# Will this change to a Trainium2 kernel pass its check?

The kernel runs 3 model parts in a row (eva02, sana, gemma270) on the 8 cores of one Trainium2 chip. It is written with Tile and Bass and kept as a source tree under src/, which a build step joins into one file. The check builds it, runs it in the instruction-level simulator with the race detector on, and compares the outputs with a reference. The source before the change passes.

## The change

~~~diff
--- a/src/common/consts.py
+++ b/src/common/consts.py
@@ -26,10 +26,11 @@
     m.const["eye32_at"] = batch.all
 def build(m):
     nc, c = m.nc, m.const
+    m.pool.mark(nc.gpsimd.memset(c["spare"], 0.0))
     for name, value in (("ones", 1.0), ("ones32", 1.0), ("zero", 0.0), ("minus_half", -0.5)):
         c["ones_at"] = m.pool.mark(nc.gpsimd.memset(c[name], value))
     m.pool.wait(c["ones_at"])
-    m.pool.mark(nc.gpsimd.tensor_tensor(c["spare"][:, 0:1], c["ones32"][:, 0:1], c["minus_half"][:, 0:1], OP.pow))
+    m.pool.mark(nc.gpsimd.tensor_tensor(c["spare"][:, 7:8], c["ones32"][:, 0:1], c["minus_half"][:, 0:1], OP.pow))
     hot = c["hot"]
     m.dve.wait(m.dve.mark(nc.vector.memset(hot, 0.0)))
     for i in range(4):
--- a/src/common/exchange.py
+++ b/src/common/exchange.py
@@ -1,4 +1,5 @@
 from concourse.replica_groups import get_cc_xor_peer_info
+from src.common.arena import FP32
 ARMS, CORES = 128, 8
 ENGINES = 8
 def route_to_first(logical):
@@ -41,6 +42,12 @@
         s.wait_ge(there, (s.partition_id() == 0) * total)
         s.clobber_nop([s.lower_ap(whole)])
         m.also[m.sp.mark(s.nop())] = [whole]
+    def probe(self, name, mark):
+        m = self.m
+        i = len(getattr(self, "probes", []))
+        dst = m.sbuf.place(f"probe{i}", [128, 8, 2], FP32, "work", 42496 + 64 * i)
+        self.probes = getattr(self, "probes", []) + [(name, self.spread(f"probe_{name}", dst, m.const["spare"][:, 0:2], [mark], repeat="R p c -> S p R c"))]
+        return self.probes[-1][1]
     def settle(self, *arrivals):
         self.m.pool.wait(*self.sent.values(), *arrivals)
 
--- a/src/eva02/attend.py
+++ b/src/eva02/attend.py
@@ -63,6 +63,7 @@
     peaks.find(m, L, 1, 0, 4)
     peaks.to_row(m, L, 0, 1, 7)
     after_rows()
+    m.pe.wait(m.exchange.probe("rows", L.row_at[0, 1]))
     scores(m, L, 0)
     scores(m, L, 1)
     peaks.find(m, L, 1, 1, 6)
@@ -77,6 +78,7 @@
             scores(m, L, 8)
         elif step == 7:
             scores(m, L, 9)
+            m.pe.wait(m.exchange.probe("head0", L.p_free[step % 3]))
             divide(m, L, 0)
         elif step < 14:
             scores(m, L, step + 2)
--- a/src/eva02/layer.py
+++ b/src/eva02/layer.py
@@ -20,6 +20,7 @@
     norm_in.normalize(m, L, 0)
     norm_in.stats(m, L, range(5, 8))
     norm_in.join(m, L, 1)
+    probe = m.exchange.probe("stats", L.stats_at)
     norm_in.transposes(m, L, 0)
     norm_in.leave(m, L, 0, cols, [act] * 4)
     norm_in.normalize(m, L, 1)
@@ -42,6 +43,8 @@
     m.stream.done("e_qkv", L.v_done)
     L.early_free = [L.v_done]
     rope.combine(m, L, "q", 1)
+    m.pe.wait(probe)
+    m.pe.wait(m.exchange.probe("arm", L.arm_at["q", 1][1]))
     qkv.keep_v(m, L, 1)
 def rest(m, L, cols, rows, with_half):
     marks = project.project(m, L, rows)
--- a/src/schedule.py
+++ b/src/schedule.py
@@ -43,6 +43,7 @@
         for x in (cols, scols, gcols):
             x.clear()
         cols.load(m.act)
+        m.pe.wait(m.exchange.probe("start", m.const["ones_at"]))
         eva02.begin(m, E)
         eva02.fill(m, E)
         tokens.load_own(m, E)
~~~

## Review

The change adds a probe method in src/common/exchange.py that places tiles from offset 42496 and sends "spare" through spread. What do spread, its semaphores and its queue look like in this file?

~~~text
$ cat -n src/common/exchange.py | sed -n '1,70p'
1	from concourse.replica_groups import get_cc_xor_peer_info
2	ARMS, CORES = 128, 8
3	ENGINES = 8
4	def route_to_first(logical):
5	    peer = get_cc_xor_peer_info(logical, logical % CORES)
6	    mask, kept = peer.peer_dma_mask, 0
7	    for bit in range(16):
8	        if mask >> bit & 1 and kept.bit_count() < ENGINES:
9	            kept |= 1 << bit
10	    assert kept.bit_count() == ENGINES
11	    return peer.peer_pid, peer.peer_routing_id, kept
12	class Exchange:
13	    def __init__(self, m):
14	        self.m = m
15	        self.sent = {}
16	    def semaphores(self, name):
17	        return self.m.tc.alloc_semaphore(f"{name}_there"), self.m.tc.alloc_semaphore(f"{name}_here")
18	    def spread(self, name, out, in_, after, **pattern):
19	        m = self.m
20	        there, here = self.semaphores(name)
21	        m.pool.wait(*after)
22	        m.nc.gpsimd.remote_dma_broadcast_einops(out, in_, remote_sem=there, local_sem=here, **pattern)
23	        self.sent[name] = (here, m.nc.gpsimd.remote_dma_broadcast_local_sem_inc, None)
24	        return (there, 16, None)
25	    def to_first(self, name, whole, in_, after):
26	        m, g = self.m, self.m.nc.gpsimd
27	        there, here = self.semaphores(name)
28	        m.pool.wait(*after)
29	        for arm in g.switch_core_id(n=ARMS):
30	            rank = arm.logical % CORES
31	            if rank:
32	                g.remote_dma(whole[rank * 128 : (rank + 1) * 128, :], in_, there, here, *route_to_first(arm.logical))
33	            else:
34	                g.sem_inc(here, ENGINES)
35	        self.sent[name] = (here, ENGINES, None)
36	        m.pool.mark(g.memset(m.const["spare"][:, 6:7], 0.0))
37	        return there
38	    def await_at_first(self, there, whole):
39	        m, s = self.m, self.m.nc.sync
40	        total = (CORES - 1) * ENGINES
41	        s.wait_ge(there, (s.partition_id() == 0) * total)
42	        s.clobber_nop([s.lower_ap(whole)])
43	        m.also[m.sp.mark(s.nop())] = [whole]
44	    def settle(self, *arrivals):
45	        self.m.pool.wait(*self.sent.values(), *arrivals)
~~~

Lines 18 to 24 show that spread waits on the Pool engine, sends, and returns a wait of 16 on a fresh semaphore. Which lines of src place tiles, and which regions and offsets stand near 42496?

~~~text
$ grep -rnE '\.place\(|42496|"work"' src
src/sana/plan.py:8:        w = Shelf(m.sbuf, "s", "work")
src/sana/plan.py:19:        w2 = Shelf(m.sbuf, "s", "work", mark)
src/sana/plan.py:24:        w3 = Shelf(m.sbuf, "s", "work", mark)
src/sana/plan.py:27:        self.shares = m.sbuf.place("s_shares", [128, 8, C.SHARE], FP32, "mail", 2048)
src/sana/plan.py:28:        self.state = m.sbuf.place("s_state", [128, 8 * C.SHARE], BF16, "mail", 2048 + 8 * C.SHARE * 4)
src/schedule.py:33:    consts.place(m, shelf)
src/common/arena.py:12:    "work": END - BASE - 16 * 1024 - SLOT_BYTES * SLOTS - 34816 - MAIL_BYTES,
src/common/arena.py:46:        t = self.sbuf.place(f"{self.prefix}_{name}", shape, dtype, self.region, self.at)
src/common/stream.py:10:        ring = m.sbuf.place("ring", [128, arena.SLOTS, arena.SLOT_BYTES // 2], BF16, "ring", 0)
src/gemma270/plan.py:9:        self.k = s.place("g_k", [128, C.SEQS, C.TILES, 2, 128], BF16, "early", 0)
src/gemma270/plan.py:10:        self.v = s.place("g_v", [128, C.SEQS, C.TILES, 2, 128], BF16, "early", 17408)
src/gemma270/plan.py:11:        w = Shelf(s, "g", "work", 35840)
src/gemma270/plan.py:43:        self.all = s.place("g_all", [128, 8, C.KT, 2], FP32, "mail", 3904)
src/gemma270/plan.py:44:        self.parts = s.place("g_parts", [128, 8, C.KT * C.TOKENS], FP32, "mail", 4256)
src/eva02/plan.py:9:        w = Shelf(s, "e", "work")
src/eva02/plan.py:26:        self.mixT = place("e_mixT", [128, C.TOKENS], BF16, "work", 38368)
src/eva02/plan.py:27:        self.own = place("e_own", [128, C.D], BF16, "work", 40416)
src/eva02/plan.py:29:        f = Shelf(s, "f", "work")
~~~

Apart from the probe's own call in the diff, the spread method's call sites are not yet printed. Which lines of src use spread, spare or settle?

~~~text
$ grep -rnE 'spread\(|spare|settle\(|exchange|alloc_semaphore' src
src/sana/mix.py:6:    return m.exchange.spread("shares", L.shares, L.part, [L.part_at], rearrange="R p (S c) -> S p R c")
src/sana/mix.py:11:    L.state_at = m.exchange.spread("state", L.state, L.total, [m.dve.mark(inst)], repeat="R p c -> S p (R c)")
src/schedule.py:3:from src.common.exchange import Exchange
src/schedule.py:27:    m.stream, m.exchange = Stream(m), Exchange(m)
src/schedule.py:72:        sana.run(m, S, scols, rows, lambda: there.append(m.exchange.to_first("y0", y0_all, E.y, E.y_at)), while_state_travels)
src/schedule.py:74:        m.exchange.await_at_first(there[0], y0_all)
src/schedule.py:78:        gemma.attention(m, G, S.y_at, lambda: there.append(m.exchange.to_first("y1", y1_all, S.y, [S.y_at])))
src/schedule.py:79:        m.exchange.await_at_first(there[1], y1_all)
src/schedule.py:84:        m.exchange.settle()
src/common/stream.py:12:        self.sems = [m.tc.alloc_semaphore(f"slot{i}") for i in range(arena.SLOTS)]
src/common/machine.py:7:        self.sem = tc.alloc_semaphore(f"{name}_count")
src/common/machine.py:31:        self.sem = tc.alloc_semaphore(name)
src/common/machine.py:53:        self.exchange = None
src/common/consts.py:18:    for name, n, dtype in (("ones", 128, BF16), ("ones32", 128, FP32), ("zero", 8, FP32), ("minus_half", 16, FP32), ("spare", 8, FP32)):
src/common/consts.py:32:    m.pool.mark(nc.gpsimd.tensor_tensor(c["spare"][:, 0:1], c["ones32"][:, 0:1], c["minus_half"][:, 0:1], OP.pow))
src/common/exchange.py:17:        return self.m.tc.alloc_semaphore(f"{name}_there"), self.m.tc.alloc_semaphore(f"{name}_here")
src/common/exchange.py:18:    def spread(self, name, out, in_, after, **pattern):
src/common/exchange.py:36:        m.pool.mark(g.memset(m.const["spare"][:, 6:7], 0.0))
src/common/exchange.py:44:    def settle(self, *arrivals):
src/gemma270/tables.py:5:    dve.wait(cols.ready, m.exchange.sent["mix"])
src/gemma270/project.py:25:    L.all_at = m.exchange.spread(
src/gemma270/ffn.py:48:    got = m.exchange.spread("parts", L.parts, flat, [done], repeat="R p c -> S p R c")
src/eva02/project.py:7:    L.recv_at = m.exchange.spread("mix", L.recv, L.mixT, L.mixT_at, rearrange="R p (S t) -> S p R t")
~~~

The grep printed e_mixT at 38368 and e_own at 40416 in region "work", plus two shelves in src/eva02/plan.py. What else lies there, how far does it extend, and do bytes from 42496 belong to any of those tiles?

~~~text
$ cat -n src/eva02/plan.py | sed -n '1,60p'
1	from src.common.arena import BF16, FP32, Shelf
2	from src.eva02 import config as C
3	from src.common.stream import Load
4	class Plan:
5	    def __init__(self, m):
6	        s, place = m.sbuf, m.sbuf.place
7	        self.x = place("e_x", [128, 8, C.D], BF16, "early", 0)
8	        self.hT = place("e_hT", [128, C.KT, C.TOKENS], BF16, "early", 16384)
9	        w = Shelf(s, "e", "work")
10	        self.cosT = w.put("cosT", [128, C.TOKENS], BF16)
11	        self.sinT = w.put("sinT", [128, C.TOKENS], BF16)
12	        self.raw = {"q": w.put("qb", [128, C.TOKENS], BF16), "k": w.put("kb", [128, C.TOKENS], BF16)}
13	        self.t1 = w.put("t1", [128, 2, 512], BF16)
14	        self.t2 = w.put("t2", [128, 2, 512], BF16)
15	        self.arm = {"q": w.put("qa", [128, 2, C.TOKENS], BF16), "k": w.put("ka", [128, 2, C.TOKENS], BF16)}
16	        self.va = w.put("va", [128, 8, 2, 66], BF16)
17	        self.p = w.put("p", [128, 3, C.TOKENS], BF16)
18	        self.peak = w.put("peak", [128, 2, 8], FP32)
19	        self.peak16 = w.put("peak16", [128, 2, 8], BF16)
20	        self.over = w.put("over", [128, 2, 8], FP32)
21	        self.mix = w.put("mix", [128, 8, 128], BF16)
22	        self.trig = w.put("trig", [128, 2, 8, 32], BF16)
23	        self.stats = w.put("stats", [128, 8, 2, 6], FP32)
24	        self.mv = w.put("mv", [128, 8, 2], FP32)
25	        self.rstd = w.put("rstd", [128, 8], FP32)
26	        self.mixT = place("e_mixT", [128, C.TOKENS], BF16, "work", 38368)
27	        self.own = place("e_own", [128, C.D], BF16, "work", 40416)
28	        self.recv = place("e_recv", [128, 8, 128], BF16, "mail", 0)
29	        f = Shelf(s, "f", "work")
30	        self.x1 = f.put("x1", [128, C.D], FP32)
31	        self.z = f.put("z", [128, C.D], BF16)
32	        self.zT = f.put("zT", [128, C.KT, 128], BF16)
33	        self.silu = f.put("silu", [128, 2, C.CHUNK], FP32)
34	        self.hid = f.put("hid", [128, C.HID], FP32)
35	        self.zh = f.put("zh", [128, C.HID], BF16)
36	        self.zhT = f.put("zhT", [128, C.HID_KT, 128], BF16)
37	        self.y = f.put("y", [128, C.D], BF16)
38	        self.ffn_shelf = f
39	def ktiles(w, a, b):
40	    return w[:, a:b].rearrange("(k p) n -> p k n", p=128)
41	def loads(ins):
42	    w = {k: ins["eva02_w_" + k] for k in ("q", "k", "v", "o", "gate", "up", "down")}
43	    out = [Load("e_qkv", [(i * 1024, [128, 8, 128], ktiles(w[n], 0, 128)) for i, n in enumerate("qkv")])]
44	    for i, (a, b) in enumerate(((0, 3), (3, 6), (6, 8))):
45	        out.append(Load(f"e_o{i}", [(0, [128, b - a, C.D], ktiles(w["o"][a * 128 : b * 128, :], 0, C.D))]))
46	    for c in range(C.HID_CHUNKS):
47	        for n in ("gate", "up"):
48	            out.append(Load(f"e_{n}{c}", [(0, [128, C.KT, C.CHUNK], ktiles(w[n], c * C.CHUNK, (c + 1) * C.CHUNK))]))
49	    for i in range(7):
50	        out.append(Load(f"e_down{i}", [(0, [128, 3, C.D], ktiles(w["down"][i * 384 : (i + 1) * 384, :], 0, C.D))]))
51	    return out
~~~

The grep printed the "work" size expression at line 12 of src/common/arena.py. What are BASE, END and the other terms, and how does place check bounds and shared bytes?

~~~text
$ cat -n src/common/arena.py | sed -n '1,60p'
1	from concourse import mybir
2	FP32, BF16 = mybir.dt.float32, mybir.dt.bfloat16
3	WIDTH = {FP32: 4, BF16: 2}
4	BASE, END = 16512, 228320
5	MAIL_BYTES = 7104
6	SLOT_BYTES, SLOTS = 6912, 16
7	REGIONS = {
8	    "const": 16 * 1024,
9	    "ring": SLOT_BYTES * SLOTS,
10	    "early": 34816,
11	    "mail": MAIL_BYTES,
12	    "work": END - BASE - 16 * 1024 - SLOT_BYTES * SLOTS - 34816 - MAIL_BYTES,
13	}
14	def region_start(name):
15	    at = BASE
16	    for key, size in REGIONS.items():
17	        if key == name:
18	            return at
19	        at += size
20	    raise KeyError(name)
21	class Sbuf:
22	    def __init__(self, nc):
23	        self.nc = nc
24	        self.placed = {}
25	        nc.alloc_sbuf_tensor("slab", [128, END - BASE], mybir.dt.uint8)
26	        assert nc.sbuf_base == END, nc.sbuf_base
27	    def place(self, name, shape, dtype, region, offset):
28	        n = WIDTH[dtype]
29	        for d in shape[1:]:
30	            n *= d
31	        assert offset % 32 == 0 and offset + n <= REGIONS[region], f"{name}: {offset}+{n} > {REGIONS[region]}"
32	        at = region_start(region) + offset
33	        self.placed[name] = self.nc.alloc_sbuf_tensor_at(name, list(shape), dtype, offset=at)[:]
34	        return self.placed[name]
35	    def touched(self, instructions):
36	        aps = [getattr(a, "bass_ap", None) for i in instructions for a in (*i.ins, *i.outs)]
37	        names = {a.tensor.name for a in aps if a is not None}
38	        return [t for t in self.placed.values() if t.tensor.name in names]
39	class Shelf:
40	    def __init__(self, sbuf, prefix, region, offset=0):
41	        self.sbuf, self.prefix, self.region, self.at = sbuf, prefix, region, offset
42	    def put(self, name, shape, dtype):
43	        n = WIDTH[dtype]
44	        for d in shape[1:]:
45	            n *= d
46	        t = self.sbuf.place(f"{self.prefix}_{name}", shape, dtype, self.region, self.at)
47	        self.at += -(-n // 32) * 32
48	        return t
49	class Psum:
50	    def __init__(self, nc):
51	        self.t = nc.alloc_psum_tensor("banks", [128, 8, 512], FP32)
52	        self.free = [None] * 8
53	    def bank(self, b, cols=512):
54	        return self.t[:, b, 0:cols]
55	    def banks(self, b, n):
56	        return self.t[:, b : b + n, :]
57	    def half_words(self, b, cols=1024):
58	        return self.t[:, b, :].bitcast(BF16)[:, 0:cols]
~~~

The change puts probes in src/eva02/attend.py, of which only the diff's lines have been printed. Which values do row_at and p_free hold at the points of the rows and head0 probes?

~~~text
$ cat -n src/eva02/attend.py | sed -n '1,80p'
1	from concourse import mybir
2	from src.eva02 import peaks
3	OP = mybir.AluOpType
4	ACT = mybir.ActivationFunctionType
5	SUM_BANKS = {0: (4, 5), 1: (6, 7)}
6	def scores(m, L, step):
7	    h, tile = divmod(step, 8)
8	    pair = 2 * (step % 2)
9	    for half in range(2):
10	        m.pe.wait(L.row_at[h, half])
11	        m.bank_wait(pair + half)
12	        lhs = L.arm["k"][:, h, tile * 128 : (tile + 1) * 128]
13	        inst = m.nc.tensor.matmul(m.psum.bank(pair + half), lhs, L.arm["q"][:, h, half * 512 : half * 512 + 512], start=True, stop=True)
14	    m.act.wait(m.pe.mark(inst), L.p_free[step % 3])
15	    src = m.psum.banks(pair, 2).rearrange("p a b -> p (a b)")
16	    mark = m.act.mark(m.nc.scalar.activation(L.p[:, step % 3, :], src, ACT.Exp, bias=m.const["zero"][:, 0:1], scale=0.125))
17	    m.bank_free(mark, pair, pair + 1)
18	    L.p_at[step % 3] = mark
19	def values(m, L, step):
20	    h, tile = divmod(step, 8)
21	    m.pe.wait(L.p_at[step % 3], L.va_at)
22	    for q in range(8):
23	        bank = SUM_BANKS[h][q // 4]
24	        first = tile == 0 and q % 4 == 0
25	        if first:
26	            m.bank_wait(bank)
27	        out = m.psum.bank(bank)[:, (q % 4) * 65 : (q % 4) * 65 + 65]
28	        lhs = L.p[:, step % 3, q * 128 : (q + 1) * 128]
29	        inst = m.nc.tensor.matmul(out, lhs, L.va[:, tile, h, 0:65], start=first, stop=tile == 7, skip_group_check=True)
30	    L.p_free[step % 3] = m.pe.mark(inst)
31	def divide(m, L, h):
32	    v, dve = m.nc.vector, m.dve
33	    dve.wait(L.p_free[(h * 8 + 7) % 3])
34	    for half in range(2):
35	        bank = SUM_BANKS[h][half]
36	        src = m.psum.bank(bank, 260).rearrange("p (q e) -> p q e", e=65)
37	        over = L.over[:, h, half * 4 : half * 4 + 4]
38	        dve.wait(dve.mark(v.reciprocal(over, src[:, :, 64])))
39	        dst = L.mix[:, half * 4 : half * 4 + 4, h * 64 : h * 64 + 64]
40	        L.mix_at[h, half] = dve.mark(v.tensor_tensor(dst, src[:, :, 0:64], over.unsqueeze(2).to_broadcast([128, 4, 64]), OP.mult))
41	        m.bank_free(L.mix_at[h, half], bank)
42	def turn_mix(m, L, cols):
43	    L.mixT_at = []
44	    for half, lane in ((0, m.act), (1, m.dve)):
45	        m.pe.wait(L.mix_at[0, half], L.mix_at[1, half])
46	        m.bank_wait(half)
47	        ps = m.psum.half_words(half, 512)
48	        for i in range(4):
49	            inst = m.nc.tensor.transpose(ps[:, i * 128 : (i + 1) * 128], L.mix[:, half * 4 + i, :], m.const["eye"])
50	        lane.wait(m.pe.mark(inst))
51	        dst, bias = L.mixT[:, half * 512 : half * 512 + 512], cols.col("eva02_b_v", 0)
52	        if lane is m.act:
53	            inst = m.nc.scalar.activation(dst, ps, ACT.Identity, bias=bias, scale=1.0)
54	        else:
55	            inst = m.nc.vector.tensor_scalar(dst, ps, bias, None, OP.add)
56	        L.mixT_at.append(lane.mark(inst))
57	        m.bank_free(L.mixT_at[-1], half)
58	def run(m, L, cols, after_rows):
59	    for tile in range(8):
60	        peaks.find(m, L, 0, tile, 2 * (tile % 3))
61	        if tile == 4:
62	            peaks.to_row(m, L, 0, 0, 6)
63	    peaks.find(m, L, 1, 0, 4)
64	    peaks.to_row(m, L, 0, 1, 7)
65	    after_rows()
66	    scores(m, L, 0)
67	    scores(m, L, 1)
68	    peaks.find(m, L, 1, 1, 6)
69	    for step in range(16):
70	        values(m, L, step)
71	        if step < 6:
72	            scores(m, L, step + 2)
73	            peaks.find(m, L, 1, step + 2, 6)
74	        elif step == 6:
75	            peaks.to_row(m, L, 1, 0, 6)
76	            peaks.to_row(m, L, 1, 1, 7)
77	            scores(m, L, 8)
78	        elif step == 7:
79	            scores(m, L, 9)
80	            divide(m, L, 0)
~~~

Open hazards: probe bytes 42496 on shared with a "work" tile (src/common/arena.py checks the region's end, not overlap), blocked Pool order, early sends. The layout printed in src/gemma270/plan.py begins its work shelf at 35840, which may reach 42496. Which gemma tiles lie there and how large are they?

~~~text
$ cat -n src/gemma270/plan.py | sed -n '1,60p'
1	from src.common.arena import BF16, FP32, Shelf
2	from src.common.machine import Batch
3	from src.common.stream import Load
4	from src.gemma270 import config as C
5	class Plan:
6	    def __init__(self, m, y1):
7	        self.y1 = y1
8	        s = m.sbuf
9	        self.k = s.place("g_k", [128, C.SEQS, C.TILES, 2, 128], BF16, "early", 0)
10	        self.v = s.place("g_v", [128, C.SEQS, C.TILES, 2, 128], BF16, "early", 17408)
11	        w = Shelf(s, "g", "work", 35840)
12	        self.one_plus = w.put("one_plus", [128, 20], FP32)
13	        self.gain = w.put("gain", [128, 5, 2], FP32)
14	        self.rot = w.put("rot", [128, 2, 5, 2], FP32)
15	        self.xT = w.put("xT", [128, C.KT, 2], FP32)
16	        self.sq = w.put("sq", [128, 80], FP32)
17	        self.rstd = w.put("rstd", [128, 5], FP32)
18	        self.diag = w.put("diag", [128, 6, 16], FP32)
19	        self.tmp = w.put("tmp", [128, 80], FP32)
20	        self.h = w.put("h", [128, C.KT, 2], BF16)
21	        self.qkv = w.put("qkv", [128, 12, 2], FP32)
22	        self.a = w.put("a", [128, 5, 2, 2], FP32)
23	        self.b = w.put("b", [128, 5, 2, 2], FP32)
24	        self.q16 = w.put("q16", [128, 2, 2, 4], BF16)
25	        self.k16 = w.put("k16", [128, 2, 2], BF16)
26	        self.prod = w.put("prod", [128, 2, 2, 4], FP32)
27	        self.s = w.put("s", [128, 2, C.TILES + 1, 4], FP32)
28	        self.p = w.put("p", [128, 2, C.TILES + 1, 4], BF16)
29	        self.peak = w.put("peak", [128, 8], FP32)
30	        self.top = w.put("top", [128, 8], FP32)
31	        self.sums = w.put("sums", [128, 8], FP32)
32	        self.fresh = w.put("fresh", [128, 2, 2, 4], FP32)
33	        self.mix = w.put("mix", [128, 8, 2], BF16)
34	        self.y = w.put("y", [128, C.KT, 2], FP32)
35	        self.xm = w.put("xm", [128, C.KT, 2], FP32)
36	        self.h2 = w.put("h2", [128, C.KT, C.TOKENS], BF16)
37	        self.gelu = w.put("gelu", [128, 2, C.TOKENS], FP32)
38	        self.hid = w.put("hid", [128, 2, C.TOKENS], BF16)
39	        self.part = w.put("part", [128, C.KT, C.TOKENS], FP32)
40	        self.fin = w.put("fin", [128, C.KT, C.TOKENS], FP32)
41	        self.out16 = w.put("out16", [128, C.KT, C.TOKENS], BF16)
42	        self.rows = w.put("rows", [128, C.D], BF16)
43	        self.all = s.place("g_all", [128, 8, C.KT, 2], FP32, "mail", 3904)
44	        self.parts = s.place("g_parts", [128, 8, C.KT * C.TOKENS], FP32, "mail", 4256)
45	def cols():
46	    n = lambda x: "gemma270_" + x
47	    return [(n("g_a"), 5), (n("g_a2"), 5), (n("g_m"), 5), (n("g_m2"), 5), (n("g_qn"), 2), (n("g_kn"), 2), (n("cos"), 1), (n("sin"), 1)]
48	def ktiles(w, a, b, rows=None):
49	    lo, hi = rows or (0, w.shape[0])
50	    return w[lo:hi, a:b].rearrange("(k p) n -> p k n", p=128)
51	def loads(ins):
52	    w = {k: ins["gemma270_w_" + k] for k in ("q", "k", "v", "o", "gate", "up", "down")}
53	    return [
54	        Load("g_q0", [(0, [128, 5, 640], ktiles(w["q"], 0, 640))]),
55	        Load("g_q1k", [(0, [128, 5, 384], ktiles(w["q"], 640, 1024)), (1920, [128, 5, 256], ktiles(w["k"], 0, 256))]),
56	        Load("g_vg", [(0, [128, 5, 256], ktiles(w["v"], 0, 256)), (1280, [128, 5, 256], ktiles(w["gate"], 0, 256))]),
57	        Load("g_o0", [(0, [128, 5, 640], ktiles(w["o"], 0, 640, (0, 640)))]),
58	        Load("g_o1d", [(0, [128, 3, 640], ktiles(w["o"], 0, 640, (640, 1024))), (1920, [128, 2, 640], ktiles(w["down"], 0, 640))]),
59	        Load("g_up", [(0, [128, 5, 256], ktiles(w["up"], 0, 256))]),
60	    ]
~~~

The start probe would send before other cores show any progress. Which lines of src hold a barrier, a handshake or the program's caller?

~~~text
$ grep -rnE 'barrier|handshake|transpose\(|TileContext|program\(|tile_critical' src
src/main.py:10:    schedule.program(tc, ins, outs)
src/schedule.py:22:def program(tc, ins, outs):
src/common/turn.py:10:        inst = m.nc.tensor.transpose(out[0:n, i * 128 : i * 128 + src.shape[0]], src, m.const["eye"][0 : src.shape[0], 0 : src.shape[0]])
src/common/machine.py:61:        with self.tc.tile_critical(name=name, done=done):
src/common/consts.py:88:        done = m.pe.mark(m.nc.tensor.transpose(out, self.raw[0 : self.total, :], m.const["eye"][0 : self.total, 0 : self.total]))
src/gemma270/ffn.py:70:        inst = t.transpose(m.psum.half_words(1)[0:N, k * 128 : (k + 1) * 128], L.out16[:, k, :], m.const["eye"])
src/gemma270/attend.py:36:    dve.wait(m.pe.mark(t.transpose(turned, L.peak, m.const["eye32"])))
src/gemma270/qkv.py:11:        inst = t.transpose(ps[:, k, :], L.y1[:, k * 128 : (k + 1) * 128], m.const["eye"])
src/eva02/attend.py:49:            inst = m.nc.tensor.transpose(ps[:, i * 128 : (i + 1) * 128], L.mix[:, half * 4 + i, :], m.const["eye"])
~~~

The tiles of the printed plans are known, but shelves and Pool's own waits go on elsewhere. Which lines of src use the Pool engine, the Pool lane, or further shelf puts?

~~~text
$ grep -rnE 'pool\.|gpsimd|shelf\.put|_shelf|stats_at|arm_at|row_at\[' src
src/common/norm.py:7:    m.pool.wait(m.dve.mark(m.nc.vector.tensor_scalar(out, var, eps, None, OP.add)), m.const["ones_at"])
src/common/norm.py:9:    return m.pool.mark(m.nc.gpsimd.tensor_tensor(out, out, half, OP.pow))
src/common/norm.py:13:        self.stats = shelf.put(f"{name}_stats", [128, pieces, 6], FP32)
src/common/norm.py:14:        self.mv = shelf.put(f"{name}_mv", [128, 2], FP32)
src/common/norm.py:15:        self.rstd = shelf.put(f"{name}_rstd", [128, 1], FP32)
src/common/norm.py:16:        self.nmr = shelf.put(f"{name}_nmr", [128, 1], FP32)
src/common/machine.py:46:        self.pool = Lane(tc, nc.gpsimd, "pool")
src/common/consts.py:14:    c["raw"] = shelf.put("raw", [128, 256], FP32)
src/common/consts.py:16:    c["pair"] = shelf.put("pair", [128, 256], BF16)
src/common/consts.py:19:        c[name] = shelf.put(name, [128, n], dtype)
src/common/consts.py:20:    c["hot"] = shelf.put("hot", [128, 4, 128], BF16)
src/common/consts.py:30:        c["ones_at"] = m.pool.mark(nc.gpsimd.memset(c[name], value))
src/common/consts.py:31:    m.pool.wait(c["ones_at"])
src/common/consts.py:32:    m.pool.mark(nc.gpsimd.tensor_tensor(c["spare"][:, 0:1], c["ones32"][:, 0:1], c["minus_half"][:, 0:1], OP.pow))
src/common/consts.py:42:        self.t = shelf.put("rows", [128, slots, width], BF16)
src/common/consts.py:45:        self.zeroed = self.m.pool.mark(self.m.nc.gpsimd.memset(self.t, 0.0))
src/common/consts.py:66:        self.raw = shelf.put(f"stage_{group}", [128, 128], BF16)
src/common/consts.py:67:        self.t = shelf.put(f"cols_{group}", [128, total], FP32)
src/common/consts.py:69:        self.zeroed = self.m.pool.mark(self.m.nc.gpsimd.memset(self.raw, 0.0))
src/common/exchange.py:21:        m.pool.wait(*after)
src/common/exchange.py:22:        m.nc.gpsimd.remote_dma_broadcast_einops(out, in_, remote_sem=there, local_sem=here, **pattern)
src/common/exchange.py:23:        self.sent[name] = (here, m.nc.gpsimd.remote_dma_broadcast_local_sem_inc, None)
src/common/exchange.py:26:        m, g = self.m, self.m.nc.gpsimd
src/common/exchange.py:28:        m.pool.wait(*after)
src/common/exchange.py:36:        m.pool.mark(g.memset(m.const["spare"][:, 6:7], 0.0))
src/common/exchange.py:45:        self.m.pool.wait(*self.sent.values(), *arrivals)
src/gemma270/rms.py:17:    m.pool.wait(mean)
src/gemma270/rms.py:18:    m.dve.wait(m.pool.mark(m.nc.gpsimd.tensor_tensor(r, r, m.const["minus_half"][0:n, 0:1], OP.pow)))
src/eva02/tokens.py:27:    m.pool.wait(L.trig_at)
src/eva02/tokens.py:32:            done = m.pool.mark(m.nc.gpsimd.tensor_copy(dst, src))
src/eva02/norm_in.py:11:            L.stats_at = dve.mark(v.bn_stats(L.stats[:, t, h, :], L.x[:, t, h * 512 : (h + 1) * 512]))
src/eva02/norm_in.py:13:    m.dve.wait(L.stats_at)
src/eva02/layer.py:3:    g, pool = m.nc.gpsimd, m.pool
src/eva02/layer.py:4:    pool.wait(pool.so_far)
src/eva02/layer.py:8:            pool.wait(pool.mark(g.memset(L.arm[n][other, h, :], value)))
src/eva02/layer.py:9:    L.arm_filled = pool.so_far
src/eva02/layer.py:10:    L.va_ones = pool.mark(g.memset(L.va, 1.0))
src/eva02/layer.py:13:    L.raw_at, L.products_at, L.turn_free, L.turns, L.arm_at, L.row_at, L.peak_at, L.mix_at = {}, {}, [None, None], 0, {}, {}, {}, {}
src/eva02/project.py:22:    L.mo = Moments(m, L.ffn_shelf, "mo", 2)
src/eva02/rope.py:25:    L.arm_at[n, g] = [a, b]
(47 lines in all)
~~~

The gemma tiles in src/gemma270/plan.py are sized by config names. Which values do C.D, C.TOKENS and C.KT hold in that config?

~~~text
$ grep -rnE '^(D|TOKENS|KT|HID|CHUNK|TILES|SEQS|HID_KT|N|[A-Z_, ]+) *=' src/gemma270
src/gemma270/config.py:1:D, HEADS, HEAD, FFN_OWN = 640, 4, 256, 256
src/gemma270/config.py:2:PAST = 2176
src/gemma270/config.py:3:SEQS, CORES = 2, 8
src/gemma270/config.py:4:EPS = 1e-6
src/gemma270/config.py:5:KT = D // 128
src/gemma270/config.py:6:TILES = PAST // 128
src/gemma270/config.py:7:SCORE_SCALE = 0.0625
src/gemma270/config.py:8:TOKENS = SEQS * CORES
src/gemma270/tables.py:2:OP = mybir.AluOpType
src/gemma270/project.py:3:OP = mybir.AluOpType
src/gemma270/rms.py:3:OP = mybir.AluOpType
src/gemma270/ffn.py:3:OP = mybir.AluOpType
src/gemma270/ffn.py:4:ACT = mybir.ActivationFunctionType
src/gemma270/ffn.py:5:N = C.TOKENS
src/gemma270/cache.py:3:GROUPS = [(b, t, min(t + 4, C.TILES)) for b in range(C.SEQS) for t in range(0, C.TILES, 4)]
src/gemma270/attend.py:3:OP = mybir.AluOpType
src/gemma270/attend.py:4:ACT = mybir.ActivationFunctionType
src/gemma270/attend.py:5:T = C.TILES
src/gemma270/qkv.py:4:OP = mybir.AluOpType
~~~

The sum in src/gemma270/plan.py needs no more lines, but line 27 of src/eva02/plan.py needs C.D for the end of e_own. What is C.D, and what do C.HID and C.CHUNK give for the f shelf?

~~~text
$ cat -n src/eva02/config.py | sed -n '1,20p'
1	D, HID, HEADS, HEAD = 1024, 2688, 16, 64
2	TOKENS, CORES, OWN = 1024, 8, 128
3	EPS = 1e-6
4	KT = D // 128
5	HID_KT = HID // 128
6	CHUNK = 384
7	HID_CHUNKS = HID // CHUNK
8	SCORE_SCALE = 0.125
~~~

The Pool engine would block on row_at, set in src/eva02/peaks.py by the calls at lines 62 and 64 of src/eva02/attend.py. On which lane does to_row place row_at, and what does it wait for?

~~~text
$ cat -n src/eva02/peaks.py | sed -n '1,60p'
1	from concourse import mybir
2	OP = mybir.AluOpType
3	ROW = (64, 0)
4	def find(m, L, h, tile, pair):
5	    q, k = L.arm["q"], L.arm["k"]
6	    for half in range(2):
7	        m.pe.wait(L.arm_at["q", tile // 4], L.arm_at["k", half])
8	        m.bank_wait(pair + half)
9	        rhs = k[:, h, half * 512 : half * 512 + 512]
10	        inst = m.nc.tensor.matmul(m.psum.bank(pair + half), q[:, h, tile * 128 : (tile + 1) * 128], rhs, start=True, stop=True)
11	    m.dve.wait(m.pe.mark(inst))
12	    both = m.psum.banks(pair, 2).rearrange("p a b -> p (a b)")
13	    mark = L.peak_at[h, tile] = m.dve.mark(m.nc.vector.tensor_reduce(L.peak[:, h, tile : tile + 1], both, mybir.AxisListType.X, OP.max))
14	    m.bank_free(mark, pair, pair + 1)
15	def to_row(m, L, h, half, bank):
16	    tiles = range(half * 4, half * 4 + 4)
17	    four = slice(half * 4, half * 4 + 4)
18	    m.pool.wait(L.peak_at[h, tiles[-1]])
19	    m.pe.wait(m.pool.mark(m.nc.gpsimd.tensor_copy(L.peak16[:, h, four], L.peak[:, h, four])))
20	    m.bank_wait(bank)
21	    row = slice(ROW[h], ROW[h] + 1)
22	    for i, t in enumerate(tiles):
23	        out = m.psum.bank(bank)[row, i * 128 : (i + 1) * 128]
24	        inst = m.nc.tensor.matmul(out, L.peak16[:, h, t : t + 1], m.const["eye"], start=True, stop=True)
25	    m.act.wait(m.pe.mark(inst), L.arm_filled)
26	    mark = m.act.mark(m.nc.scalar.copy(L.arm["q"][row, h, half * 512 : half * 512 + 512], m.psum.bank(bank)[row, :]))
27	    m.bank_free(mark, bank)
28	    L.row_at[h, half] = mark
~~~

The src/eva02/peaks.py lines put row_at on the ACT lane, fed by PE and Pool work issued earlier, and D is 1024. No printed src line holds a handshake before remote sends, before or after the change. The sending code's own limits were not shown, nor was the Pool lane. Does the changed kernel pass with these open?

## Verdict

1. Five broadcasts of spare[:, 0:2] are added; PE waits for each arrival.
2. Bytes: "work" has 42912 bytes (src/common/arena.py 4-12). Five 64-byte probes take 42496 to 42816. e_own ends at 40416 + 2 * 1024 = 42464. The gemma shelf's printed puts from 35840 sum to 5440, ending at 41280; the printed f shelf ends lower. Closed for these tiles; puts outside those plans were not all read.
3. Source: the spare memset precedes ones_at on Pool, and consts.py line 31 waits for it before any probe. The pow now writes column 7, and exchange.py line 36 column 6; the sends read columns 0 and 1. Closed.
4. Counts: each probe has its own semaphores and the 16 that spread returns (exchange.py 20-24). No full count of semaphores was made.
5. Order: row_at is an ACT mark fed by earlier Pool and PE work (peaks.py 18-28); p_free precedes its PE wait; stats_at is an earlier DVE mark. arm_at comes from rope.combine, whose body was not read: likely no cycle.
6. Early sends: no handshake in src; open, and it weighs most. The mix send likewise lacked one, which closes nothing, but passing is likely.

Forecast: passes.

## The check

~~~text
tile_stack_eva02_sana_gemma270.py: 40 modules, 1667 lines
Relative error of output 0 in the simulator: 4.629e-03
Relative error of output 1 in the simulator: 4.217e-03
Relative error of output 2 in the simulator: 5.546e-03
1 passed
~~~

## What the pass rests on

The changed kernel passed, so the open doubt about a handshake did not stop this check. The memset of spare in src/common/consts.py line 29 is what writes column 1 for the sends. Which lines of lib/concourse/bass_interp.py report uninitialized reads?

~~~text
$ grep -rnE 'uninitialized|potentially conflicting' lib/concourse/bass_interp.py
(nothing)
~~~

The memset and the moved pow stand in the changed src/common/consts.py. How do these lines now read?

~~~text
$ cat -n src/common/consts.py | sed -n '27,36p'
27	def build(m):
28	    nc, c = m.nc, m.const
29	    m.pool.mark(nc.gpsimd.memset(c["spare"], 0.0))
30	    for name, value in (("ones", 1.0), ("ones32", 1.0), ("zero", 0.0), ("minus_half", -0.5)):
31	        c["ones_at"] = m.pool.mark(nc.gpsimd.memset(c[name], value))
32	    m.pool.wait(c["ones_at"])
33	    m.pool.mark(nc.gpsimd.tensor_tensor(c["spare"][:, 7:8], c["ones32"][:, 0:1], c["minus_half"][:, 0:1], OP.pow))
34	    hot = c["hot"]
35	    m.dve.wait(m.dve.mark(nc.vector.memset(hot, 0.0)))
36	    for i in range(4):
~~~

The five sends read spare columns 0 and 1; the memset at line 29 writes all columns, the pow column 7 and the memset in to_first column 6. Which lines of the changed src write or read spare, so that it is known whether anything else fills column 1?

~~~text
$ grep -rnE spare src
src/common/consts.py:18:    for name, n, dtype in (("ones", 128, BF16), ("ones32", 128, FP32), ("zero", 8, FP32), ("minus_half", 16, FP32), ("spare", 8, FP32)):
src/common/consts.py:29:    m.pool.mark(nc.gpsimd.memset(c["spare"], 0.0))
src/common/consts.py:33:    m.pool.mark(nc.gpsimd.tensor_tensor(c["spare"][:, 7:8], c["ones32"][:, 0:1], c["minus_half"][:, 0:1], OP.pow))
src/common/exchange.py:37:        m.pool.mark(g.memset(m.const["spare"][:, 6:7], 0.0))
src/common/exchange.py:49:        self.probes = getattr(self, "probes", []) + [(name, self.spread(f"probe_{name}", dst, m.const["spare"][:, 0:2], [mark], repeat="R p c -> S p R c"))]
~~~

The grep showed the complete list: line 29 of src/common/consts.py writes all of spare, while its line 33 writes column 7 and line 37 of src/common/exchange.py column 6.

The memset of spare at src/common/consts.py line 29 is the only writer of columns 0 and 1, which every probe sends (src/common/exchange.py line 49). The other writers touch column 7 (consts.py line 33) and column 6 (exchange.py line 37). Without the memset the sends read SBUF bytes that no instruction has written. No wait is lost and the marks shift together, so the kernel should fail as a bad read with an uninitialized message on the first probe, with no data race and no deadlock.

~~~diff
--- a/src/common/consts.py
+++ b/src/common/consts.py
@@ -26,7 +26,6 @@
     m.const["eye32_at"] = batch.all
 def build(m):
     nc, c = m.nc, m.const
-    m.pool.mark(nc.gpsimd.memset(c["spare"], 0.0))
     for name, value in (("ones", 1.0), ("ones32", 1.0), ("zero", 0.0), ("minus_half", -0.5)):
         c["ones_at"] = m.pool.mark(nc.gpsimd.memset(c[name], value))
     m.pool.wait(c["ones_at"])
~~~

Bad read: the run should stop at the start probe's broadcast on Pool, with a message that the bytes of spare, columns 0 and 1, are uninitialized. Neither the race detector nor a deadlock should be named.

~~~text
tile_stack_eva02_sana_gemma270.py: 40 modules, 1666 lines
E   concourse.bass_interp.WorkerFailure: Worker process crashed during simulation: 1 (exit code 1), 2 (exit code 1), 3 (exit code 1), 4 (exit code 1), 5 (exit code 1), 6 (exit code 1), 7 (exit code 1), 8 (exit code 1)
E   Worker 1 raised RuntimeError: Attempt to read data for sbuf tensor timed_kernel/c_spare_182 (id: 95) accessed memory that's uninitialized [len(self.mem_ids) = 124]
E   caused by RuntimeError: in instruction I-241: OpDebugInfo(OpDebugInfoData { op_name: None, tensorizer_id: None, filename: Some("tile_stack_eva02_sana_gemma270.py"), lineno: Some(85), bass_funcname: Some("common_exchange__Exchange.spread"), kernel_name: Some("test_tile_stack_eva02_sana_gemma270:timed_kernel"), 
E   (The other workers' errors are in this exception's `raised`, and on stderr.)
1 failed
~~~

## Why

In src/common/consts.py, the Pool memset at line 29 writes all of the tile spare before the five probes broadcast its columns 0 and 1 (src/common/exchange.py, line 49). The other writers, consts.py line 33 and exchange.py line 37, touch columns 7 and 6. With that memset the check passed; with it alone removed, eight workers crashed, and worker 1's error was an uninitialized read of c_spare in an instruction of Exchange.spread. The runs do not isolate the Pool wait on ones_at at line 32, the pow's move from column 0 to column 7, or the placement from 42496, past e_own's end at 42464.

In these runs, the kernel held where the bytes that the printed sends of mixT or spare read had writers ahead of them, and failed where columns 0 and 1 of spare had none.

Read before the verdict: src/common/exchange.py:1-70, src/eva02/plan.py:1-60, src/common/arena.py:1-60, src/eva02/attend.py:1-80, src/gemma270/plan.py:1-60, src/eva02/config.py:1-20, src/eva02/peaks.py:1-60.
